# Will this change to a Trainium2 kernel pass its check?

The kernel runs 3 model parts in a row (loftr, citri, dsdec) on the 8 cores of one Trainium2 chip. It is written with Tile and Bass and kept as a source tree under src/, which a build step joins into one file. The check builds it, runs it in the instruction-level simulator with the race detector on, and compares the outputs with a reference. The source before the change passes.

## The change

~~~diff
--- a/src/dsdec/run.py
+++ b/src/dsdec/run.py
@@ -11,10 +11,12 @@
             cache.piece(k, s, i, engine, (), bank)
         warm.spin(k, 1, bank=4)
 def beside_sums(k):
-    with Section(k, "beside_sums", pe="ident lat3 b0 b1 " + k.rest.touches(20), act="latT b0", dve="latT b1") as s:
+    with Section(k, "beside_sums", pe="ident ones lat0 lat3 b0 b1 b3 b5 " + k.rest.touches(20), act="latT b0", dve="latT b1 b3") as s:
         for i, engine, bank in ((6, "act", 0), (7, "dve", 1)):
             cache.piece(k, s, i, engine, (), bank)
-        s.pe(k.rest.steps(20)[0])
+        k.rest.steps(20)
+        cache.piece(k, s, 1, "dve", (), 3)
+        warm.spin(k, 5, bank=5)
 def fill(k, *names):
     with Section(k, "fill_" + names[0], pool=" ".join(names)) as s:
         absorb.fill(k, s, *names)
--- a/src/loftr/mix.py
+++ b/src/loftr/mix.py
@@ -19,7 +19,7 @@
         wait(v, marks[t])
         marks[t] = s.dve(v.reciprocal(k["inv"][0:rows, n, :], k["inv"][0:rows, n, :]))
     return marks
-def run(k, s, ready):
+def run(k, s, ready, meanwhile):
     nc, v, done = k.nc, k.nc.vector, {}
     inverse = denominators(k, s, ready)
     for t, (first, rows, banks) in TILES.items():
@@ -35,6 +35,7 @@
             wait(v, done[t, half], inverse[t])
             out = k["mix" + t][0:rows, 256 * half:256 * half + 256].rearrange("p (h n) -> p h n", n=HEAD)
             done[t, half] = s.dve(v.tensor_tensor(out, num, inv, ALU.mult))
+    meanwhile()
     marks = []
     for half, bank in enumerate(TURN):
         ps = k.bank16(bank)[:, 0:2 * TOKENS].rearrange("p (c t) -> p c t", c=2)
--- a/src/loftr/run.py
+++ b/src/loftr/run.py
@@ -28,7 +28,7 @@
                  dve="vecs b_q1 qm qe qT b2 b3") as s:
         query.run(k, s)
         attn_out.start(k)
-        warm.spin(k, 6, bank=4)
+        warm.spin(k, 8, bank=4)
 def middle(k):
     with Section(k, "loftr_middle",
                  pe="land_state ident sx qT mixa mixb mixT pick bias1 x2na x2nb h2T hidT xT_lo xT_hi un perm lat0 lat1 ones vec_rows2 "
@@ -44,13 +44,12 @@
             for i in numbers:
                 pieces.append(cache.piece(k, s, i, "act", pieces[-1] if pieces else (), bank))
         warm.spin(k, 3, bank=6)
-        mixed = mix.run(k, s, state_in)
+        mixed = mix.run(k, s, state_in, lambda: warm.spin(k, 5, bank=6))
         def behind_output():
+            warm.spin(k, 3, bank=6)
             piece(0, bank=4)
-            warm.spin(k, 3, bank=6)
-            piece(1, bank=4)
             later = vectors.turn(k, s, vectors.SECOND, "vec_rows2", "vecs2", 2)
-            warm.spin(k, 3, bank=6)
+            warm.spin(k, 4, bank=6)
             return later
         h2, x2 = attn_out.run(k, s, mixed, behind_output)
         warm.spin(k, 2, bank=6)
~~~

## Review

The diff moves a piece of the cache work from loftr_middle into beside_sums and adds spins on banks 4, 5 and 6 (on bank 4 by a higher count in a call that was there). Starting from the hunk in src/loftr/run.py: what does loftr_middle claim for each engine, and how do piece, warm.spin and mix.run follow each other there?

~~~text
$ cat -n src/loftr/run.py | sed -n '1,75p'
1	from src.citri import conv, taps
2	from src.common import vectors, warm
3	from src.common.names import ACT
4	from src.common.sync import Section
5	from src.dsdec import cache
6	from src.loftr import attn_out, handover, keys, mix, mlp, norm_in, query, state
7	from src.loftr.config import SIDE
8	def front(k):
9	    with Section(k, "loftr_front",
10	                 pe="ones vec_rows tap_rows xna xnb hT ident pick bias w_k w_v ka kb vxa vxb b0 b1 b2 b3 b4 b5 b6 b7",
11	                 act="primed half hT vecs kma kea kmb keb vxa b1 b4 b6 b7",
12	                 dve="xa xb stats statsb stat_a stat_b xna xnb vecs hT kma kmb kea keb ka kb vxb b0 b1 b2 b3 b5 b7",
13	                 pool="stat_a stat_b half") as s:
14	        warm.prime(k, s, ACT.Exp)
15	        warm.spin(k, 13, bank=6)
16	        normed = norm_in.normed(k, s, k["xa"][:, :], k["xb"][0:SIDE, :], k["xna"][:, :], k["xnb"][0:SIDE, :])
17	        early = vectors.turn(k, s, vectors.FIRST, "vec_rows", "vecs", 7)
18	        warm.spin(k, 5, bank=6)
19	        ready = norm_in.first(k, s, *normed, early, lambda: warm.spin(k, 3, bank=6))
20	        keys.biases(k)
21	        warm.spin(k, 4, bank=6)
22	        keys.run(k, s, ready)
23	        s.early(("act", s.count["act"]), "part")
24	        s.early(("dve", s.count["dve"]), "part")
25	        s.early(vectors.turn(k, s, vectors.TAPS, "tap_rows", "taps", 5), "taps")
26	def queries(k):
27	    with Section(k, "loftr_query", pe="hT w_q ones xa xb ident pick bias1 b2 b3 b4 b5 b7", act="qm qe",
28	                 dve="vecs b_q1 qm qe qT b2 b3") as s:
29	        query.run(k, s)
30	        attn_out.start(k)
31	        warm.spin(k, 6, bank=4)
32	def middle(k):
33	    with Section(k, "loftr_middle",
34	                 pe="land_state ident sx qT mixa mixb mixT pick bias1 x2na x2nb h2T hidT xT_lo xT_hi un perm lat0 lat1 ones vec_rows2 "
35	                    "b0 b1 b2 b3",
36	                 act="primed half sx mixT x2a x2b h2T hidT xT_hi edges cstat un hTc vecs2 latT b0 b1 b2 b3",
37	                 dve="sx inv mixa mixb mixT stats statsb stat_a stat_b x2na x2nb h2T x2a x2b ident taps diag_a xT_lo edges "
38	                     "cstats cstat un hTc vecs2 b0 b1 b2 b3",
39	                 pool="stat_a stat_b cstat half xT_lo xT_hi x48s") as s:
40	        state_in = state.run(k, s)
41	        warm.prime(k, s, ACT.Gelu_apprx_tanh)
42	        pieces = []
43	        def piece(*numbers, bank=None):
44	            for i in numbers:
45	                pieces.append(cache.piece(k, s, i, "act", pieces[-1] if pieces else (), bank))
46	        warm.spin(k, 3, bank=6)
47	        mixed = mix.run(k, s, state_in)
48	        def behind_output():
49	            piece(0, bank=4)
50	            warm.spin(k, 3, bank=6)
51	            piece(1, bank=4)
52	            later = vectors.turn(k, s, vectors.SECOND, "vec_rows2", "vecs2", 2)
53	            warm.spin(k, 3, bank=6)
54	            return later
55	        h2, x2 = attn_out.run(k, s, mixed, behind_output)
56	        warm.spin(k, 2, bank=6)
57	        hidden = mlp.up(k, s, h2)
58	        diag = taps.by_dve(k, s, 0)
59	        y = {("a", 0): mlp.down(k, s, "a", 0, hidden), ("b", 0): mlp.down(k, s, "b", 0, ready=[x2]), ("a", 1): mlp.down(k, s, "a", 1)}
60	        _, low = handover.run(k, s, 0, y["a", 0], y["b", 0])
61	        y["b", 1] = mlp.down(k, s, "b", 1)
62	        s.early(("pe", s.count["pe"]), "w_o w_mup w_mdown")
63	        conv.convolve(k, s, 0, low, diag)
64	        turned, high = handover.run(k, s, 1, y["a", 1], y["b", 1])
65	        for half, ready in enumerate((low, high)):
66	            handover.kept(k, s, half, ready)
67	        first = conv.convolve(k, s, 1)
68	        s.early(first, "diag_a")
69	        conv.convolve(k, s, 2, high)
70	        last = conv.convolve(k, s, 3)
71	        s.early(last, "diag_b b4 b5 b6 b7")
72	        piece(2, bank=3)
73	        warm.spin(k, 5, bank=4)
74	        normed = conv.normed(k, s, first, last)
75	        for mark in (y["b", 1], high):
~~~

Lines 43 to 54 of src/loftr/run.py show pieces chained through pieces[-1], banks 4 and 6 under loftr_middle, and mix.run before behind_output. The rest of middle was cut at line 75. From the diff's cache.piece calls: what does piece wait for, which latT bytes and which bank does it write, and which lat tile does it read?

~~~text
$ cat -n src/dsdec/cache.py | sed -n '1,60p'
1	from src.common.sync import wait
2	from src.dsdec.config import LATC, OWN_HEADS, PASTC, SEQS
3	BANK, KEYS = {"dve": 6, "act": 7}, (3, 5)
4	PIECES = [(b, c) for b in range(SEQS) for c in range(0, LATC, 2)] + [(0, LATC), (4, LATC)]
5	def blocks(k, i):
6	    b, c = PIECES[i]
7	    if c < LATC:
8	        at = [(n, 128 * (c + x)) for x in range(2) for n in range(PASTC)]
9	        return [k[f"lat{b}"][:, n, lo:lo + 128] for n, lo in at], k["latT"][:, b, c:c + 2, :].rearrange("p x e -> p (x e)")
10	    top = min(b + 4, SEQS)
11	    return ([k["rot"][:, j, 128 * m:128 * m + 128] for j in range(b, top) for m in range(2)],
12	            k["rotT"][:, b:top, :, :].rearrange("p j m e -> p (j m e)"))
13	def turn(k, s, i, bank, *last):
14	    sources, ps = blocks(k, i)[0], k.bank16(bank)
15	    wait(k.nc.tensor, *last)
16	    for n, source in enumerate(sources):
17	        m = k.nc.tensor.transpose(ps[:, 128 * n:128 * n + 128], source, k["ident"][:, :])
18	    return s.pe(m)
19	def take(k, s, i, engine, bank, *ready):
20	    sources, out = blocks(k, i)
21	    ps = k.bank16(bank)[:, 0:128 * len(sources)]
22	    wait(k.nc.scalar if engine == "act" else k.nc.vector, *ready)
23	    return s.act(k.nc.scalar.copy(out, ps)) if engine == "act" else s.dve(k.nc.vector.tensor_copy(out, ps))
24	def piece(k, s, i, engine, last=(), bank=None):
25	    bank = BANK[engine] if bank is None else bank
26	    return (take(k, s, i, engine, bank, turn(k, s, i, bank, *last)),)
27	def keys_up(k, s):
28	    nc = k.nc
29	    turned = [k.bank16(bank)[:, 0:512] for bank in KEYS]
30	    for h in range(OWN_HEADS):
31	        for c in range(LATC):
32	            m = nc.tensor.transpose(turned[h][:, 128 * c:128 * c + 128], k["w_uk"][:, c, h, :], k["ident"][:, :])
33	    wait(nc.scalar, s.pe(m))
34	    for h in range(OWN_HEADS):
35	        s.act(nc.scalar.copy(k["ukT"][:, h, :], turned[h]))
~~~

In src/dsdec/cache.py the transposes of a piece wait for last (line 15) and its copy waits for the mark of the transposes (lines 22 and 26); with PIECES line 4, turn and take use the lat and latT of lines 7 to 9 and k.bank16(bank) of lines 14 and 21. The diff gives piece 1 an empty last and bank 3. What else do beside_sums and its neighbours in src/dsdec/run.py claim, and does anything there order latT or bank 3?

~~~text
$ cat -n src/dsdec/run.py | sed -n '1,62p'
1	from src.citri import finish, pool
2	from src.common import warm
3	from src.common.names import ACT
4	from src.common.sync import Section
5	from src.dsdec import absorb, cache, context, ffn, fresh, merge, project, scores
6	ROTATIONS = (12, 0), (13, 3)
7	LATS = " ".join(f"lat{b}" for b in range(6))
8	def turn_behind_norm(k):
9	    with Section(k, "cache_b", pe="lat1 lat2 ident ones b4 b5 b6 b7", act="latT b7", dve="latT b5 b6") as s:
10	        for i, engine, bank in ((3, "dve", 6), (4, "act", 7), (5, "dve", 5)):
11	            cache.piece(k, s, i, engine, (), bank)
12	        warm.spin(k, 1, bank=4)
13	def beside_sums(k):
14	    with Section(k, "beside_sums", pe="ident lat3 b0 b1 " + k.rest.touches(20), act="latT b0", dve="latT b1") as s:
15	        for i, engine, bank in ((6, "act", 0), (7, "dve", 1)):
16	            cache.piece(k, s, i, engine, (), bank)
17	        s.pe(k.rest.steps(20)[0])
18	def fill(k, *names):
19	    with Section(k, "fill_" + names[0], pool=" ".join(names)) as s:
20	        absorb.fill(k, s, *names)
21	def query(k):
22	    with Section(k, "dsdec_query",
23	                 pe="land_ysum sel w_sq mean16 squeezed w_ex sqT ones ident hT1 w_qd0 w_qd1 w_kv qn ukT qnT qr xT_lo xT_hi "
24	                    "w_uk b0 b1 b3 b5 b6 b7 " + k.rest.touches(12),
25	                 act="vecs2 squeezed gate xdT sqT qnT msg_q ukT b0 b3 b5 b6",
26	                 dve="vecs2 mean16 gate half_ls gls y48 x48 y48s yg xdT hT1 small qn kvs turns qc qs qr msg_q b0 b1 b2 b3 b4 b5 b7",
27	                 pool="small half") as s:
28	        spare = iter((lambda: k.rest.steps(3), lambda: k.rest.steps(3),
29	                      lambda: (last.append(s.pe(k.rest.steps(6)[0])), cache.keys_up(k, s), warm.spin(k, 3, bank=6))))
30	        last = []
31	        gate = pool.run(k, s, lambda: next(spare)())
32	        projected = project.run(k, s, [lambda half=half: finish.kept(k, s, half, gate) for half in range(2)],
33	                                lambda: last.append(finish.scaled(k, s, last[0])))
34	        finish.turned_x(k, last[1])
35	        absorb.run(k, s, *projected)
36	def wait_for_queries(k):
37	    with Section(k, "dsdec_wait", pe="ident ones yg lat4 lat5 rot b0 b2 b3 b4 b5 b6 b7", act="latT b2 b6",
38	                 dve="xdT xsel latT b4 b7") as s:
39	        last = {"act": (), "dve": ()}
40	        def piece(i, engine):
41	            last[engine] = cache.piece(k, s, i, engine, last[engine], 6 if engine == "act" else 7)
42	        finish.own(k, s)
43	        for engine in ("act", "dve"):
44	            s.early((engine, s.count[engine]), "y1")
45	        for i, engine in ((8, "act"), (9, "dve"), (10, "act"), (11, "dve")):
46	            piece(i, engine)
47	        merge.residual(k, s)
48	        for i, bank in ROTATIONS:
49	            cache.turn(k, s, i, bank)
50	        warm.spin(k, 2, bank=5)
51	def score(k):
52	    with Section(k, "dsdec_score", pe="ones q32 qd latT rotT new newT rotn rotnT ident b1 b5 b6 b7",
53	                 act="land_q land_k junk q32 qd p small rotT b3 b5", pool="small half",
54	                 dve="land_q land_k q32 small turns kc ks rotn g_c new newT rotnT rotT dots owner spread b0 b1 b5 b6") as s:
55	        ready = scores.operands(k, s)
56	        turned = [cache.take(k, s, i, engine, bank) for (i, bank), engine in zip(ROTATIONS, ("dve", "act"))]
57	        new = fresh.normed(k, s)
58	        dense = scores.dense(k, s)
59	        warm.spin(k, 2, bank=7)
60	        for t in range(2):
61	            scores.past(k, t, ready[t])
62	        top = scores.top(k, s, scores.rotations(k, s, *turned))
~~~

Lines 13 to 17 of src/dsdec/run.py show that the old beside_sums marked rest.steps(20) with s.pe; the new text leaves it unmarked and puts the marked piece 1 and a spin behind it. Those lines show claims; latT and bank 3 order is open. How does Section, imported on line 4, turn claims, marks and early into waits and releases?

~~~text
$ cat -n src/common/sync.py | sed -n '1,80p'
1	ENGINES = ("pe", "act", "dve", "pool")
2	def lines(tc):
3	    return {e: tc.alloc_semaphore(f"line_{e}") for e in ENGINES}
4	class Section:
5	    def __init__(self, k, name, **uses):
6	        self.k, self.uses, self.done = k, uses, {}
7	        self.count, self.marks = dict.fromkeys(ENGINES, 0), 0
8	        self.guard = k.tc.tile_critical(name=name, done=self.done)
9	    def __enter__(self):
10	        self.guard.__enter__()
11	        return self
12	    def __exit__(self, *error):
13	        if error[0] is None:
14	            for e, names in self.uses.items():
15	                assert self.count[e], f"{e} has no mark"
16	                self.early((self.k.lines[e], self.count[e]), names)
17	            assert all(e in self.uses for e in ENGINES if self.count[e]), "an engine's tensors are not listed"
18	        return self.guard.__exit__(*error)
19	    def early(self, mark, names):
20	        mark = (self.k.lines.get(mark[0], mark[0]), mark[1]) if isinstance(mark[0], str) else mark
21	        self.done.setdefault(mark, []).extend(self.k[n][:] for n in names.split())
22	    def _mark(self, engine, inst):
23	        self.marks += 1
24	        inst.then_inc(self.k.lines[engine], self.marks - self.count[engine])
25	        self.count[engine] = self.marks
26	        return self.k.lines[engine], self.marks
27	    def pe(self, inst):
28	        return self._mark("pe", inst)
29	    def act(self, inst):
30	        return self._mark("act", inst)
31	    def dve(self, inst):
32	        return self._mark("dve", inst)
33	    def pool(self, inst):
34	        return self._mark("pool", inst)
35	def wait(engine, *marks):
36	    for sem, count in marks:
37	        engine.wait_ge(sem, count)
~~~

In src/common/sync.py lines 14 to 16 release each engine's listed tiles at that engine's last mark in the section. The new beside_sums puts warm.spin behind that mark, and middle releases banks b4 to b7 through early. From the call warm.spin in the diff: what does spin write and read, is it marked, and does it claim its bank?

~~~text
$ cat -n src/common/warm.py | sed -n '1,30p'
1	def spin(k, count, bank=7):
2	    one = k["ones"][:, 0:1]
3	    for _ in range(count):
4	        k.nc.tensor.matmul(k.bank(bank), one.to_broadcast([128, 128]), one.to_broadcast([128, 512]), start=True, stop=True)
5	def prime(k, s, func):
6	    return s.act(k.nc.scalar.activation(k["primed"][:, :], k["half"][:, :], func))
~~~

In src/common/warm.py lines 1 to 4 spin matmuls ones over k.bank(bank) in full, with no mark and no wait. The diff calls it on bank 6 inside mix.run, between two loops that read PSUM. From that hunk of src/loftr/mix.py: which banks do TILES and TURN name, who still reads them when meanwhile() runs, and what waits stand around it?

~~~text
$ cat -n src/loftr/mix.py | sed -n '1,55p'
1	from src.common.names import ALU
2	from src.common.sync import wait
3	from src.loftr.config import CHUNKS, HEAD, ROWS, SIDE, TOKENS
4	TILES = {"a": (0, ROWS, (0, 1)), "b": (ROWS, SIDE, (2, 3))}
5	DEN, AT, TURN = 4, 480, (6, 0)
6	def denominators(k, s, ready):
7	    nc, v, marks = k.nc, k.nc.vector, {}
8	    wait(nc.tensor, *ready)
9	    for n, (t, (first, rows, _)) in enumerate(TILES.items()):
10	        for c in range(CHUNKS):
11	            at = AT + 8 * n + 2 * c
12	            m = nc.tensor.matmul(k.bank(DEN)[0:rows, at:at + 2], k["qT"][:, c, first:first + rows],
13	                                 k["sx"][:, c, HEAD::HEAD + 1], start=True, stop=True)
14	        marks[t] = s.pe(m)
15	    wait(v, marks["b"])
16	    for n, (t, (_, rows, _)) in enumerate(TILES.items()):
17	        marks[t] = s.dve(v.tensor_scalar(k["inv"][0:rows, n, :], k.bank(DEN)[0:rows, AT + 8 * n:AT + 8 * n + 8], 1e-6, None, ALU.add))
18	    for n, (t, (_, rows, _)) in enumerate(TILES.items()):
19	        wait(v, marks[t])
20	        marks[t] = s.dve(v.reciprocal(k["inv"][0:rows, n, :], k["inv"][0:rows, n, :]))
21	    return marks
22	def run(k, s, ready):
23	    nc, v, done = k.nc, k.nc.vector, {}
24	    inverse = denominators(k, s, ready)
25	    for t, (first, rows, banks) in TILES.items():
26	        for c in range(CHUNKS):
27	            m = nc.tensor.matmul(k.bank(banks[c // 2])[0:rows, 130 * (c % 2):130 * (c % 2) + 130], k["qT"][:, c, first:first + rows],
28	                                 k["sx"][:, c, :], start=True, stop=True)
29	            if c % 2:
30	                done[t, c // 2] = s.pe(m)
31	    for half in range(2):
32	        for n, (t, (_, rows, banks)) in enumerate(TILES.items()):
33	            num = k.bank(banks[half])[0:rows, 0:260].rearrange("p (h n) -> p h n", n=HEAD + 1)[:, :, 0:HEAD]
34	            inv = k["inv"][0:rows, n, 4 * half:4 * half + 4].unsqueeze(2).to_broadcast([rows, 4, HEAD])
35	            wait(v, done[t, half], inverse[t])
36	            out = k["mix" + t][0:rows, 256 * half:256 * half + 256].rearrange("p (h n) -> p h n", n=HEAD)
37	            done[t, half] = s.dve(v.tensor_tensor(out, num, inv, ALU.mult))
38	    marks = []
39	    for half, bank in enumerate(TURN):
40	        ps = k.bank16(bank)[:, 0:2 * TOKENS].rearrange("p (c t) -> p c t", c=2)
41	        wait(nc.tensor, done["a", half], done["b", half])
42	        for c in range(2):
43	            cols = slice(256 * half + 128 * c, 256 * half + 128 * c + 128)
44	            nc.tensor.transpose(ps[:, c, 0:ROWS], k["mixa"][:, cols], k["ident"][:, :])
45	            m = nc.tensor.transpose(ps[:, c, ROWS:TOKENS], k["mixb"][0:SIDE, cols], k["ident"][0:SIDE, 0:SIDE])
46	        m, out = s.pe(m), k["mixT"][:, 2 * half:2 * half + 2, :]
47	        wait(nc.scalar if half else v, m)
48	        marks.append(s.act(nc.scalar.copy(out, ps)) if half else s.dve(v.tensor_copy(out, ps)))
49	    return marks
~~~

In src/loftr/mix.py line 5 puts DEN in bank 4 and TURN in banks 6 and 0; the PSUM readers ahead of meanwhile() use DEN and TILES banks 0 to 3, so its spins on bank 6 precede the line 44 transposes. The diff also has piece 1 read lat0 later, in beside_sums: where is lat0 allocated and freed, and where is beside_sums called?

~~~text
$ grep -rnE 'beside_sums|turn_behind_norm|lat\{|LATS|lat[0-9]\b|latT|attn_out\.|\.middle\(|\.queries\(|class Rest|k\.rest|\.free\(|release\(' src
src/citri/mlp.py:51:class Rest:
src/citri/run.py:7:    k.rest = mlp.Rest(k)
src/schedule.py:55:    loftr.queries(k)
src/schedule.py:60:    loftr.middle(k)
src/schedule.py:61:    dsdec.turn_behind_norm(k)
src/schedule.py:74:    dsdec.beside_sums(k)
src/schedule.py:79:    k.stream.run("stream_late", dsdec_load.middle(k))
src/loftr/run.py:30:        attn_out.start(k)
src/loftr/run.py:34:                 pe="land_state ident sx qT mixa mixb mixT pick bias1 x2na x2nb h2T hidT xT_lo xT_hi un perm lat0 lat1 ones vec_rows2 "
src/loftr/run.py:36:                 act="primed half sx mixT x2a x2b h2T hidT xT_hi edges cstat un hTc vecs2 latT b0 b1 b2 b3",
src/loftr/run.py:55:        h2, x2 = attn_out.run(k, s, mixed, behind_output)
src/dsdec/plan.py:6:    lat = [Slot(f"lat{b}", (128, PASTC, 512), BF16, "latn", 4096 * b, "load", "context") for b in range(SEQS)]
src/dsdec/plan.py:13:        Slot("latT", (128, SEQS, LATC, 512), BF16, "latt", 0, "cache", "scores"),
src/dsdec/run.py:7:LATS = " ".join(f"lat{b}" for b in range(6))
src/dsdec/run.py:8:def turn_behind_norm(k):
src/dsdec/run.py:9:    with Section(k, "cache_b", pe="lat1 lat2 ident ones b4 b5 b6 b7", act="latT b7", dve="latT b5 b6") as s:
src/dsdec/run.py:13:def beside_sums(k):
src/dsdec/run.py:14:    with Section(k, "beside_sums", pe="ident lat3 b0 b1 " + k.rest.touches(20), act="latT b0", dve="latT b1") as s:
src/dsdec/run.py:17:        s.pe(k.rest.steps(20)[0])
src/dsdec/run.py:24:                    "w_uk b0 b1 b3 b5 b6 b7 " + k.rest.touches(12),
src/dsdec/run.py:28:        spare = iter((lambda: k.rest.steps(3), lambda: k.rest.steps(3),
src/dsdec/run.py:29:                      lambda: (last.append(s.pe(k.rest.steps(6)[0])), cache.keys_up(k, s), warm.spin(k, 3, bank=6))))
src/dsdec/run.py:37:    with Section(k, "dsdec_wait", pe="ident ones yg lat4 lat5 rot b0 b2 b3 b4 b5 b6 b7", act="latT b2 b6",
src/dsdec/run.py:38:                 dve="xdT xsel latT b4 b7") as s:
src/dsdec/run.py:52:    with Section(k, "dsdec_score", pe="ones q32 qd latT rotT new newT rotn rotnT ident b1 b5 b6 b7",
src/dsdec/run.py:69:    with Section(k, "dsdec_context", pe=f"ones p spread spreadT p32 new ctx ident {LATS} b0 b4 b5 b6",
src/dsdec/cache.py:9:        return [k[f"lat{b}"][:, n, lo:lo + 128] for n, lo in at], k["latT"][:, b, c:c + 2, :].rearrange("p x e -> p (x e)")
src/dsdec/scores.py:24:            k.nc.tensor.matmul(k.bank(PAST)[32 * g:32 * g + 32, :], k["q32"][:, c, j, :], k["latT"][:, j, c, :],
src/dsdec/load.py:8:    return [(f"lat{b}", k[f"lat{b}"][:, :, :], lat[b]) for b in range(SEQS)]
src/dsdec/context.py:26:                m = nc.tensor.matmul(out[32 * g:32 * g + 32, :], k["p32"][:, n, j, :], k[f"lat{j}"][:, n, :], start=False,
~~~

The grep places lat0 to lat5 at src/dsdec/plan.py line 6 (load to context) and latT at line 13 (cache to scores), so both outlast piece 1. It also shows Rest at src/citri/mlp.py line 51, while beside_sums is called at src/schedule.py line 74. Which banks does rest.steps(20) write, do b3 or b5 belong to it, and what does an unmarked steps leave open?

~~~text
$ cat -n src/citri/mlp.py | sed -n '1,80p'
1	from src.citri.config import CHUNKS, HIDDEN, KEPT, ROWS
2	from src.common.matmul import chain
3	from src.common.names import ACT, ALU, AX
4	from src.common.sync import wait
5	from src.common.vectors import add_bias_turned, of
6	UP = (2, 3, 4, 5)
7	FIRST, SUMS, REST = 6, 7, (2, 4)
8	def constants(k, s):
9	    s.dve(k.nc.vector.tensor_scalar(k["half_ls"][:, :], of(k, "citri_ls0", 0, CHUNKS), 0.5, None, ALU.mult))
10	    diagonal = k["ident"][0:8 * CHUNKS, 0:8 * CHUNKS].rearrange("p (r c) -> p c r", c=CHUNKS)
11	    m = s.dve(k.nc.vector.tensor_reduce(k["sel32"][:, :], diagonal, AX.X, ALU.add))
12	    wait(k.nc.vector, m)
13	    s.dve(k.nc.vector.tensor_copy(k["sel"][:, :], k["sel32"][:, :]))
14	def up(k, s):
15	    nc, v, marks = k.nc, k.nc.vector, []
16	    for group, bank in enumerate(UP):
17	        out = k.bank(bank)
18	        for q in range(4):
19	            m = chain(k, out[:, ROWS * q:ROWS * q + ROWS], [(k[f"w_up{group}"][:, c, 128 * q:128 * q + 128], k["hTc"][:, c, :])
20	                                                            for c in range(CHUNKS)], shared=True)
21	        wait(nc.scalar, s.pe(m))
22	        for pair in range(2):
23	            for q in (2 * pair, 2 * pair + 1):
24	                i = 4 * group + q
25	                m = s.act(nc.scalar.activation(k["hidc"][:, i, 1:], out[:, ROWS * q:ROWS * q + ROWS], ACT.Gelu_apprx_tanh,
26	                                               bias=of(k, "citri_b_up0", i)))
27	            part = slice(i - 1, i + 1)
28	            wait(v, m)
29	            m = s.dve(v.tensor_reduce(k["hsum32"][:, part], k["hidc"][:, part, 1:], AX.X, ALU.add))
30	            wait(v, m)
31	            marks.append(s.dve(v.tensor_copy(k["hidc"][:, part, 0:1], k["hsum32"][:, part].unsqueeze(2))))
32	    return marks
33	def block(k, i, c):
34	    return k[f"w_down{i // 4}"][:, i % 4, 128 * c:128 * c + 128]
35	def first(k, s, hidden):
36	    nc, v, ps = k.nc, k.nc.vector, k.bank16(SUMS)[0:CHUNKS, 0:128]
37	    out = k.bank(FIRST)[:, 0:CHUNKS * (KEPT + 1)].rearrange("p (c t) -> p c t", c=CHUNKS)
38	    for i in range(HIDDEN):
39	        wait(nc.tensor, *(hidden[i // 2:i // 2 + 1] if i % 2 == 0 else ()))
40	        for c in range(CHUNKS):
41	            m = nc.tensor.matmul(out[:, c, :], block(k, i, c), k["hidc"][:, i, 0:KEPT + 1], start=i + c == 0,
42	                                 stop=i == HIDDEN - 1, skip_group_check=True)
43	    wait(v, s.pe(m))
44	    m = s.dve(v.tensor_copy(k["ysum"][:, :], out[:, :, 0]))
45	    wait(nc.tensor, m)
46	    turned = s.pe(nc.tensor.transpose(ps, k["ysum"][:, :], k["ident"][:, :]))
47	    bias = of(k, "citri_b_down0", 0, CHUNKS).unsqueeze(2).to_broadcast([128, CHUNKS, KEPT])
48	    s.early(s.dve(v.tensor_tensor(k["y48s"][:, :, :], out[:, :, 1:], bias, ALU.add)), "y48s")
49	    wait(v, turned)
50	    s.dve(v.tensor_copy(k["msg_ysum"][:, :], ps))
51	class Rest:
52	    def __init__(self, k):
53	        self.k, self.next = k, 0
54	    def coming(self, count):
55	        return [divmod(n, HIDDEN) for n in range(self.next, min(self.next + count, 2 * HIDDEN))]
56	    def touches(self, count):
57	        names = {"hidc"}
58	        for half, i in self.coming(count):
59	            names |= {f"w_down{i // 4}", f"b{REST[half]}"} | ({"pick", "bias2"} if i == 0 else set())
60	        return " ".join(sorted(names))
61	    def steps(self, count):
62	        k, done = self.k, {}
63	        for half, i in self.coming(count):
64	            out = k.bank(REST[half])[:, 0:4 * (ROWS - KEPT)].rearrange("p (q t) -> p q t", q=4)
65	            for q in range(4 * (i == 0)):
66	                add_bias_turned(k, out[:, q, :], "citri_b_down0", 4 * half + q, start=q == 0)
67	            for q in range(4):
68	                m = k.nc.tensor.matmul(out[:, q, :], block(k, i, 4 * half + q), k["hidc"][:, i, KEPT + 1:], start=False,
69	                                       stop=i == HIDDEN - 1, skip_group_check=True)
70	            self.next += 1
71	            if i == HIDDEN - 1:
72	                done[half] = m
73	        return m, done
~~~

In src/citri/mlp.py line 7 REST is banks 2 and 4, so line 64 puts steps in neither b3 nor b5, and the new piece 1 mark follows them on PE. The run.py hunk now opens behind_output with spins on bank 6, which mix TURN also uses. From attn_out.run in that hunk: which waits precede behind_output, and which banks do attn_out.start and run hold?

~~~text
$ cat -n src/loftr/attn_out.py | sed -n '1,60p'
1	from src.common.matmul import chain
2	from src.common.sync import wait
3	from src.common.vectors import add_bias
4	from src.loftr import norm_in
5	from src.loftr.config import CHUNKS, ROWS, SIDE
6	TILES = {"a": (0, ROWS), "b": (ROWS, SIDE)}
7	BANKS = {"a": 7, "b": 5}
8	def start(k):
9	    nc = k.nc
10	    for t, (_, rows) in TILES.items():
11	        out = k.bank(BANKS[t])[0:rows, :]
12	        add_bias(k, out, "loftr_b_o", rows=rows)
13	        nc.tensor.matmul(out, k["ident"][0:rows, 0:rows], k["x" + t][0:rows, :], start=False, stop=False)
14	def run(k, s, mixed, meanwhile):
15	    nc, done = k.nc, {}
16	    for t, (first, rows) in TILES.items():
17	        out = k.bank(BANKS[t])[0:rows, :]
18	        for half in range(2):
19	            wait(nc.tensor, *([mixed[half]] if t == "a" else ()))
20	            terms = [(k["mixT"][:, c, first:first + rows], k["w_o"][:, c, :]) for c in range(CHUNKS)][2 * half:2 * half + 2]
21	            m = chain(k, out, terms, start=False, stop=half == 1)
22	        done[t] = s.pe(m)
23	    a, b = norm_in.normed(k, s, k.bank(BANKS["a"]), k.bank(BANKS["b"])[0:SIDE, :], k["x2na"][:, :], k["x2nb"][0:SIDE, :],
24	                          (done["a"],), (done["b"],))
25	    late = meanwhile()
26	    for engine in (nc.scalar, nc.vector):
27	        wait(engine, late)
28	    h2 = norm_in.turned(k, s, k["x2na"], k["x2nb"], k["h2T"], "loftr_g_m", "loftr_b_m", (0, 1), a, b)
29	    for t, (_, rows) in TILES.items():
30	        m = add_bias(k, k.bank(BANKS[t])[0:rows, :], "loftr_b_mdown", rows=rows, start=False)
31	    wait(nc.scalar, s.pe(m))
32	    for t, (_, rows) in TILES.items():
33	        m = s.act(nc.scalar.copy(k["x2" + t][0:rows, :], k.bank(BANKS[t])[0:rows, :]))
34	    return h2, m
~~~

In src/loftr/attn_out.py line 19 makes PE wait for both mixed marks before line 25 calls meanwhile, so the spins that open behind_output come after the bank 6 and bank 0 copies of mixT. Open: who last used b3 and b5 before beside_sums. From src/schedule.py line 74: which sections stand before and after it, and do load or collective steps lie between?

~~~text
$ cat -n src/schedule.py | sed -n '28,92p'
28	    k.stream.group("bias_early", nc.scalar, vectors.bias_rows(k, "bias"))
29	    k.stream.group("taps", nc.scalar, vectors.taps(k))
30	    k.stream.group("bias_next", nc.scalar, vectors.bias_rows(k, "bias1"))
31	    k.stream.run("stream_loftr", loftr_load.weights(k, "w_k", "w_v", "w_q", "w_o") + dsdec_load.cache(k)[0:2])
32	    k.stream.group("vectors_late", nc.sync, vectors.rows(k, "vec_rows2", vectors.LATE)
33	                   + vectors.bias_rows(k, "bias2"))
34	    k.stream.group("tables", nc.sync, consts.rest(k, table) + dsdec_load.constants(k))
35	    loftr_load.fills(k)
36	    consts.permutation(k)
37	def run(k):
38	    with k.tc.manual_schedule():
39	        k.stream = Stream(k)
40	        outputs.landings(k)
41	        landings = [k[n][:] for n in ("land_state", "land_ysum", "x48", "land_kept", "y48")] + [k.rows0, k.tail0]
42	        with open_links(k, landings, 6) as k.links:
43	            first_layers(k)
44	        landings = [k[n][:] for n in ("land_q", "land_k", "land_c", "land_m", "land_x", "land_h", "land_y")]
45	        with open_links(k, landings + [k.rows1], 8) as k.links:
46	            last_layer(k)
47	def flat(k, name):
48	    return k[name][:, :, :].rearrange("p c t -> p (c t)")
49	def first_layers(k):
50	    loads(k)
51	    loftr.front(k)
52	    gather(k, 0, k["land_state"][:, :, :], k["part"][:, :])
53	    taps.by_pool(k, 2)
54	    taps.by_pool(k, 3)
55	    loftr.queries(k)
56	    k.stream.pause("qe")
57	    k.stream.run("stream_loftr2", loftr_load.weights(k, "w_mup", "w_mdown") + dsdec_load.cache(k)[2:4])
58	    k.stream.run("stream_citri", citri_load.weights(k))
59	    taps.by_pool(k, 1)
60	    loftr.middle(k)
61	    dsdec.turn_behind_norm(k)
62	    from_first(k, 2, flat(k, "x48"), lambda r: flat(k, "x48s"))
63	    outputs.send_y0(k, 4)
64	    k.stream.run("stream_query", dsdec_load.early(k))
65	    citri.hidden(k)
66	    from_first(k, 3, k["land_kept"][:, :], lambda r: k["y48s"][:, r, :])
67	    gather(k, 1, k["land_ysum"][:, :], k["msg_ysum"][:, :], "R p f -> S (R p) f")
68	    gather(k, 5, k["y48"][:, :, :], k["land_kept"][:, :], last=True)
69	    dsdec.fill(k, "hT1", "sqT", "q32", "p32")
70	    k.stream.pause("msg_ysum", "land_kept")
71	    k.stream.run("stream_cache", dsdec_load.later(k))
72	    outputs.store_y0(k)
73	def last_layer(k):
74	    dsdec.beside_sums(k)
75	    dsdec.query(k)
76	    scatter(k, 0, k["land_q"][:, :, :], k["msg_q"][:, :, :])
77	    scatter(k, 1, k["land_k"][:, :, :], k["kvs"][:, :], "R (S j) f -> S j R f")
78	    k.stream.pause("msg_q", "kvs")
79	    k.stream.run("stream_late", dsdec_load.middle(k))
80	    dsdec.wait_for_queries(k)
81	    outputs.send_y1(k, 7)
82	    dsdec.fill(k, "hidTd", "x2hi", "x2lo")
83	    dsdec.score(k)
84	    dsdec.attend(k)
85	    scatter(k, 2, k["land_c"][:, :, :], k["msg_c"][:, :, :])
86	    dsdec.values(k)
87	    gather(k, 3, k["land_m"][:, :, :], flat(k, "mixTd"))
88	    dsdec.out(k)
89	    gather(k, 4, k["land_x"][:, :, :], flat(k, "msg_x"))
90	    k.stream.pause("x2lo")
91	    k.stream.run("stream_last", dsdec_load.last(k))
92	    dsdec.ffn_up(k)
~~~

In src/schedule.py citri.hidden is called at line 65 and beside_sums at line 74, with from_first, gather, fill, stream and store steps between them; dsdec.query follows at line 75. src/citri/mlp.py line 6 made UP banks 2 to 5 read by ACT, so b3 and b5 may still be held. Which claims does the citri section in src/citri/run.py, found through k.rest there, release on b3 and b5?

~~~text
$ cat -n src/citri/run.py | sed -n '1,40p'
1	from src.citri import mlp
2	from src.common import warm
3	from src.common.names import ACT
4	from src.common.sync import Section
5	DOWN = "w_down0 w_down1 w_down2 w_down3"
6	def hidden(k):
7	    k.rest = mlp.Rest(k)
8	    with Section(k, "citri_mlp", pe=f"hTc hidc ysum ident w_up0 w_up1 w_up2 w_up3 {DOWN} b2 b3 b4 b5 b6 b7",
9	                 act="hidc vecs2 primed half b2 b3 b4 b5", dve="ident sel32 sel half_ls hidc hsum32 ysum vecs2 msg_ysum b6 b7") as s:
10	        mlp.constants(k, s)
11	        hidden = mlp.up(k, s)
12	        warm.prime(k, s, ACT.Exp)
13	        mlp.first(k, s, hidden)
~~~

In src/citri/run.py line 9 claims b3 and b5 for ACT, and src/citri/mlp.py line 39 makes PE wait on hidden marks behind those ACT reads, so piece 1 and its spins follow them. Open: the hand-over of b3 from the piece 1 copy on DVE to dsdec_query. From guard in src/common/sync.py line 8: what do the docs say tile_critical and done wait for?

~~~text
$ grep -rnE 'tile_critical|critical section|critical block|`done`|done=' docs
(library or docs, not printed)
~~~

The docs lines (docs/trainium-docs/programming-models/02-tile.md 118 to 149) say that Tile puts no waits between the instructions of a section's body, that done values are counted from where the section is entered, and that a tile listed at more than one key counts as done once each of those keys has been reached. They do not show in full how the next section waits on b3. That point stays open.

## Verdict

1. Piece 1 moves from ACT, bank 4 in loftr_middle to DVE, bank 3 in beside_sums; spins on banks 4, 5 and 6 are added or moved.
2. Memory: src/dsdec/plan.py lines 6 and 13 keep lat0 from load to context and latT from cache to scores. The new claims list lat0, latT, ones, b3 and b5.
3. Banks 3 and 5 before: citri ACT reads them (src/citri/mlp.py lines 21 to 26), and line 39 makes PE wait on hidden marks that follow those reads. REST is banks 2 and 4, so the live sums are untouched.
4. The steps lost their own mark, but piece 1's PE mark comes behind them in PE order, and Section lines 14 to 16 release b2 and b4 at it.
5. The spins in mix on bank 6 precede the line 44 transposes on PE. The spins opening behind_output follow src/loftr/attn_out.py line 19, which waits for both mixT copies.
6. Piece 0 in bank 4 follows the DEN reads through src/loftr/mix.py line 41. Piece 2 now waits for piece 0. A later ACT mark that covered piece 1 covers piece 0 as well.
7. Weightiest, still open: b3 after the DVE copy, and the unmarked bank 5 spins, before dsdec_query. The b3 claim under DVE likely makes its entry wait; later PE writes to b5 follow in order. Likely passes.

Forecast: passes.

## The check

~~~text
tile_stack_loftr_citri_dsdec.py: 49 modules, 1805 lines
Relative error of output 0 in the simulator: 2.714e-03
Relative error of output 1 in the simulator: 3.267e-03
Relative error of output 2 in the simulator: 4.612e-03
1 passed
~~~

## What the pass rests on

The run passed; the outputs differ from the reference by 2.7e-03 to 4.6e-03. src/citri/mlp.py lines 55 to 70 leave half 1 of the sums unfinished in bank 4 while the new spins run on bank 5. From finish.kept in src/dsdec/run.py line 32: which values read REST banks, and do they reach an output?

~~~text
$ cat -n src/citri/finish.py | sed -n '1,50p'
1	from src.citri.config import CHUNKS, HALF, HALO, KEPT, ROWS
2	from src.citri.mlp import REST
3	from src.common.names import ALU
4	from src.common.sync import wait
5	def gain(k, chunks, columns):
6	    return k["gls"][:, chunks].unsqueeze(2).to_broadcast([128, chunks.stop - chunks.start, columns])
7	def kept(k, s, half, *ready):
8	    v, part = k.nc.vector, slice(HALF * half, HALF * half + HALF)
9	    wait(v, *ready)
10	    m = s.dve(v.tensor_tensor(k["xdT"][:, part, :], k["y48"][:, part, :], gain(k, part, KEPT), ALU.mult))
11	    wait(v, m)
12	    return s.dve(v.tensor_tensor(k["xdT"][:, part, :], k["xdT"][:, part, :], k["x48"][:, :, :], ALU.add))
13	def scaled(k, s, rest):
14	    v, whole, yg = k.nc.vector, slice(0, CHUNKS), k["yg"]
15	    wait(v, rest)
16	    s.dve(v.tensor_tensor(yg[:, :, 0:KEPT], k["y48s"][:, :, :], gain(k, whole, KEPT), ALU.mult))
17	    for half, bank in enumerate(REST):
18	        part = slice(HALF * half, HALF * half + HALF)
19	        y = k.bank(bank)[:, 0:HALF * (ROWS - KEPT)].rearrange("p (q t) -> p q t", q=HALF)
20	        m = s.dve(v.tensor_tensor(yg[:, part, KEPT:], y, gain(k, part, ROWS - KEPT), ALU.mult))
21	    return m
22	def turned_x(k, ready):
23	    wait(k.nc.tensor, ready)
24	    for bank in REST:
25	        for q in range(HALF):
26	            x = k["xT_hi" if q > 1 else "xT_lo"][:, q % 2, :]
27	            for lo, at in ((0, HALO + 1), (ROWS // 2, HALO)):
28	                k.nc.tensor.matmul(k.bank(bank)[lo:lo + ROWS // 2, 128 * q:128 * q + 128], x[:, at:at + ROWS - 1:2], k["ident"][:, :],
29	                                   start=q == 0, stop=False, skip_group_check=True)
30	def own(k, s):
31	    nc = k.nc
32	    for half, bank in enumerate(REST):
33	        out, cols = k.bank(bank), slice(512 * half, 512 * half + 512)
34	        for q in range(HALF):
35	            m = nc.tensor.matmul(out[:, 128 * q:128 * q + 128], k["yg"][:, HALF * half + q, :], k["ident"][:, :], start=False, stop=True,
36	                                 skip_group_check=True)
37	        m = s.pe(m)
38	        if half == 0:
39	            wait(nc.scalar, m)
40	            s.act(nc.scalar.copy(k["y1"][:, cols], out))
41	        else:
42	            wait(nc.vector, m)
43	            s.dve(nc.vector.tensor_copy(k["y1"][:, cols], out))
~~~

Line 28 of src/dsdec/run.py showed steps being taken in dsdec_query after beside_sums, so bank 4 should still be filling. From HIDDEN in src/citri/mlp.py line 55: what are HIDDEN, ROWS and KEPT, which fix the step at which half 1 begins and how many columns of its bank the sums take?

~~~text
$ grep -rnE 'HIDDEN|ROWS|KEPT' src/citri/config.py
1:ROWS, HALO, TAPS = 128, 5, 11
4:HIDDEN = 16
5:KEPT = 48
~~~

HIDDEN is 16, ROWS 128 and KEPT 48, so steps(20) ends four steps into half 1, in bank 4, and src/citri/finish.py lines 17 to 21 scale that bank by gls on the way to yg and y1. From citri_ls0 in src/citri/mlp.py line 9, which sets half_ls: does the reference show how large that layer scale is?

~~~text
$ cat -n reference.py | sed -n '1,80p'
1	"""3 layers in a row; each one after the first takes a block of the output before it, and every output is returned.
2	1. LoFTR-style linear attention on 1280 positions.
3	2. Citrinet-style block with squeeze and excitation on 1024 positions.
4	3. DeepSeek-V2-Lite latent cache, one new token a sequence on 48 positions.
5	"""
6	import jax
7	import jax.numpy as jnp
8	kernel_name = 'stack_loftr_citri_dsdec'
9	
10	def _draw(key, shape, scale, shift):
11	    return (shift + scale * jax.random.normal(key, shape, jnp.float32)).astype(jnp.bfloat16)
12	
13	def _angles(first, count, width, base):
14	    steps = base ** (-jnp.arange(0, width, 2, dtype=jnp.float32) / width)
15	    return jnp.arange(first, first + count, dtype=jnp.float32)[:, None] * steps[None, :]
16	
17	def setup_inputs():
18	    ks = jax.random.split(jax.random.key(0), 47)
19	    return {'loftr_x': _draw(ks[0], (1280, 512), 1.0, 0.0), 'loftr_g_a': _draw(ks[1], (512,), 0.1, 1.0), 'loftr_b_a': _draw(ks[2], (512,), 0.1, 0.0), 'loftr_w_q': _draw(ks[3], (512, 512), 0.044194, 0.0), 'loftr_b_q': _draw(ks[4], (512,), 0.1, 0.0), 'loftr_w_k': _draw(ks[5], (512, 512), 0.044194, 0.0), 'loftr_b_k': _draw(ks[6], (512,), 0.1, 0.0), 'loftr_w_v': _draw(ks[7], (512, 512), 0.044194, 0.0), 'loftr_b_v': _draw(ks[8], (512,), 0.1, 0.0), 'loftr_w_o': _draw(ks[9], (512, 512), 0.265165, 0.0), 'loftr_b_o': _draw(ks[10], (512,), 0.1, 0.0), 'loftr_g_m': _draw(ks[11], (512,), 0.1, 1.0), 'loftr_b_m': _draw(ks[12], (512,), 0.1, 0.0), 'loftr_w_mup': _draw(ks[13], (512, 1024), 0.044194, 0.0), 'loftr_b_mup': _draw(ks[14], (1024,), 0.1, 0.0), 'loftr_w_mdown': _draw(ks[15], (1024, 512), 0.03125, 0.0), 'loftr_b_mdown': _draw(ks[16], (512,), 0.1, 0.0), 'citri_taps0': _draw(ks[19], (11, 1024), 0
20	
21	def _ln(v, gain, bias, eps):
22	    c = v - jnp.mean(v, axis=-1, keepdims=True)
23	    return c * jax.lax.rsqrt(jnp.mean(c * c, axis=-1, keepdims=True) + eps) * gain + bias
24	
25	def _turn_dsdec(v, cos, sin):
26	    n = cos.shape[-1]
27	    lo, hi, rest = (v[..., :n].copy(), v[..., n:2 * n].copy(), v[..., 2 * n:].copy())
28	    return jnp.concatenate([lo * cos - hi * sin, hi * cos + lo * sin, rest], axis=-1)
29	
30	def _rms(v, gain, eps):
31	    return v * jax.lax.rsqrt(jnp.mean(v * v, axis=-1, keepdims=True) + eps) * gain
32	
33	def _loftr(x, g_a, b_a, w_q, b_q, w_k, b_k, w_v, b_v, w_o, b_o, g_m, b_m, w_mup, b_mup, w_mdown, b_mdown):
34	    x, g_a, b_a, w_q, b_q, w_k, b_k, w_v, b_v, w_o, b_o, g_m, b_m, w_mup, b_mup, w_mdown, b_mdown = (a.astype(jnp.float32) for a in (x, g_a, b_a, w_q, b_q, w_k, b_k, w_v, b_v, w_o, b_o, g_m, b_m, w_mup, b_mup, w_mdown, b_mdown))
35	    h = _ln(x, g_a, b_a, 1e-05)
36	    q = (jax.nn.elu(h @ w_q + b_q) + 1.0).reshape(1280, 8, 64)
37	    k = (jax.nn.elu(h @ w_k + b_k) + 1.0).reshape(1280, 8, 64)
38	    val = (h @ w_v + b_v).reshape(1280, 8, 64)
39	    state = jnp.einsum('rhe,rhf->hef', k, val)
40	    mix = jnp.einsum('the,hef->thf', q, state) / (jnp.einsum('the,he->th', q, jnp.sum(k, axis=0))[:, :, None] + 1e-06)
41	    x = x + mix.reshape(1280, 512) @ w_o + b_o
42	    h = _ln(x, g_m, b_m, 1e-05)
43	    pre = h @ w_mup + b_mup
44	    hid = jax.nn.gelu(pre, approximate=True)
45	    y = hid @ w_mdown + b_mdown
46	    x = x + y
47	    return x.astype(jnp.bfloat16)
48	
49	def _citri(x, taps0, g_a0, b_a0, w_up0, b_up0, w_down0, b_down0, w_sq0, b_sq0, w_ex0, b_ex0, ls0):
50	    x, taps0, g_a0, b_a0, w_up0, b_up0, w_down0, b_down0, w_sq0, b_sq0, w_ex0, b_ex0, ls0 = (a.astype(jnp.float32) for a in (x, taps0, g_a0, b_a0, w_up0, b_up0, w_down0, b_down0, w_sq0, b_sq0, w_ex0, b_ex0, ls0))
51	    u = x
52	    wide = jnp.pad(u, ((5, 5), (0, 0)))
53	    u = sum((wide[j:j + 1024, :] * taps0[j] for j in range(11)))
54	    h = _ln(u, g_a0, b_a0, 1e-06)
55	    hid = jax.nn.gelu(h @ w_up0 + b_up0, approximate=True)
56	    y = hid @ w_down0 + b_down0
57	    pool = jnp.mean(y, axis=0, keepdims=True)
58	    pool = jnp.maximum(pool @ w_sq0 + b_sq0, 0.0)
59	    y = y * jax.nn.sigmoid(pool @ w_ex0 + b_ex0)
60	    x = x + y * ls0
61	    return x.astype(jnp.bfloat16)
62	
63	def _dsdec(x, g_a, w_q, w_kv, g_c, lat_past, rot_past, w_uk, w_uv, w_o, g_m, w_gate, w_up, w_down, cos, sin):
64	    x, g_a, w_q, w_kv, g_c, lat_past, rot_past, w_uk, w_uv, w_o, g_m, w_gate, w_up, w_down, cos, sin = (a.astype(jnp.float32) for a in (x, g_a, w_q, w_kv, g_c, lat_past, rot_past, w_uk, w_uv, w_o, g_m, w_gate, w_up, w_down, cos, sin))
65	    h = _rms(x, g_a, 1e-06)
66	    q = (h @ w_q).reshape(48, 16, 192)
67	    down = h @ w_kv
68	    lat = _rms(down[:, :512], g_c, 1e-06)
69	    q_rot = _turn_dsdec(q[:, :, 128:], cos[:, None, :], sin[:, None, :])
70	    k_rot = _turn_dsdec(down[:, 512:], cos, sin)
71	    lats = jnp.concatenate([lat_past, lat[:, None, :]], axis=1)
72	    rots = jnp.concatenate([rot_past, k_rot[:, None, :]], axis=1)
73	    q_lat = jnp.einsum('bhe,che->bhc', q[:, :, :128], w_uk)
74	    s = (jnp.einsum('bhc,bsc->bhs', q_lat, lats) + jnp.einsum('bhr,bsr->bhs', q_rot, rots)) * 0.072168784
75	    ctx = jnp.einsum('bhs,bsc->bhc', jax.nn.softmax(s, axis=-1), lats)
76	    mix = jnp.einsum('bhc,che->bhe', ctx, w_uv).reshape(48, 2048)
77	    x = x + mix @ w_o
78	    h = _rms(x, g_m, 1e-06)
79	    hid = jax.nn.silu(h @ w_gate) * (h @ w_up)
80	    y = hid @ w_down
~~~

reference.py line 60 multiplies y by ls0 before it is added to x; its size lies in the cut part of line 19, so it was not shown. src/citri/finish.py lines 19 and 20 read bank 4 as half 1 of that y. Does the new spin in beside_sums stay harmless through its bank alone, when it fills bank 4 instead of bank 5?

The choice of bank 5 for the spins in beside_sums guards the unfinished sums of half 1. With HIDDEN 16, rest.steps(20) leaves four steps of half 1 in bank 4, and dsdec_query adds the other twelve with start=False. On bank 4 each spin overwrites the full bank with 128, a sum of 128 products of one, so bias and four steps are lost. PE alone makes these writes in order, so likely no race is reported and y1, the output of the second layer, is wrong.

~~~diff
--- a/src/dsdec/run.py
+++ b/src/dsdec/run.py
@@ -16,7 +16,7 @@
             cache.piece(k, s, i, engine, (), bank)
         k.rest.steps(20)
         cache.piece(k, s, 1, "dve", (), 3)
-        warm.spin(k, 5, bank=5)
+        warm.spin(k, 5, bank=4)
 def fill(k, *names):
     with Section(k, "fill_" + names[0], pool=" ".join(names)) as s:
         absorb.fill(k, s, *names)
~~~

Wrong values likely: the build and the race detector should pass, and output 1 should fail the comparison with a large relative error. Output 0 should stay near 2.7e-03; output 2 likely stays close, unless its 48 positions read the spoiled columns.

~~~text
tile_stack_loftr_citri_dsdec.py: 49 modules, 1805 lines
E   concourse._compat.FailWithoutRetryException: tile_critical(done=...) section critical_4240_beside_sums (traced at src/common/sync.py:10): no instruction of the body reads or writes bank5: name an access that no operand shows in a keepalive_nop (read) or clobber_nop (write) before it
1 failed
~~~

## Why

The changed kernel passed. Its beside_sums in src/dsdec/run.py claims b5 for PE, and the spins are the body's accesses to that bank. With them on bank 4 and the claim unchanged, the build refused the section: no instruction of the body reads or writes bank5. No run isolates why the values hold; likely REST in src/citri/mlp.py, which keeps the unfinished sums in banks 2 and 4, and line 39 there, where PE waits behind ACT's reads of banks 3 and 5.

The try slipped where it expected the build to pass: its edit left b5 claimed without an access, so the forecast wrong values were never tested.

In beside_sums, the source before the change and the passing version accessed every bank they claimed; the try that claimed b5 without accessing it was refused.

Read before the verdict: src/loftr/run.py:1-75, src/dsdec/cache.py:1-60, src/dsdec/run.py:1-62, src/common/sync.py:1-80, src/common/warm.py:1-30, src/loftr/mix.py:1-55, src/citri/mlp.py:1-80, src/loftr/attn_out.py:1-60, src/schedule.py:28-92, src/citri/run.py:1-40.
